# Will this change to a Trainium2 kernel pass its check?

The kernel runs 3 model parts in a row (tinystar, lstm, stablelm) on the 8 cores of one Trainium2 chip. It is written with Tile and Bass and kept as a source tree under src/, which a build step joins into one file. The check builds it, runs it in the instruction-level simulator with the race detector on, and compares the outputs with a reference. The source before the change passes.

## The change

~~~diff
--- a/src/common/warm.py
+++ b/src/common/warm.py
@@ -5,9 +5,4 @@
     if n:
         s.pe.mark(last)
         s.done(s.pe, arena.pairs[bank // 2])
-def pace(s, arena, bank, lhs, rhs, n, cycles=240):
-    for _ in range(n):
-        s.pe.wait_self()
-        s.lanes.nc.tensor.nop(cycle_cnt=cycles)
-        warm(s, arena, bank, lhs, rhs, 1)
 
--- a/src/duet.py
+++ b/src/duet.py
@@ -1,7 +1,7 @@
 from src.common import norm
 from src.common.order import Section
 from src.common.types import Act
-from src.common.warm import pace
+from src.common.warm import warm
 from src.lstm import cell, project, start, steps
 from src.lstm.config import FORGET, IN
 from src.stablelm import attend, heads, load, output
@@ -15,7 +15,8 @@
     def hidden(self, s):
         self.keys.turn(s, 20)
     def wait(self, s):
-        heads.fold(s, self.arena, self.sl, 0, 4)
+        heads.shift(s, self.arena, self.c, self.sl, 0, 4)
+        heads.fold(s, self.sl, 0)
     def hand_over(self, s, ready):
         start.turned(s, self.arena, self.c, self.ls, ready)
 class Duet:
@@ -34,14 +35,14 @@
         return lambda s: cell.drive(s, self.arena, self.ls, i, quarters, step)
     def second_drive(self, s):
         self.drive(0, range(4), (1,))(s)
-    def fold(self, s):
+    def shift(self, s):
         for n in (1, 2):
-            heads.fold(s, self.arena, self.sl, n, 3 + n)
-    def settle(self, s):
-        s.pe.wait(s.dve, s.stated)
-    def pace(self, n, bank=5, cycles=240):
+            heads.shift(s, self.arena, self.c, self.sl, n, 3 + n)
+    def fold(self, n):
+        return lambda s: heads.fold(s, self.sl, n)
+    def warm(self, n, bank=5):
         def piece(s):
-            pace(s, self.arena, bank, self.c.ident[:], self.ls.w_back[:, 0, :], n, cycles)
+            warm(s, self.arena, bank, self.c.ident[:], self.ls.w_back[:, 0, :], n)
             s.done(s.pe, self.c.ident)
         return piece
     def stored(self, *tensors):
@@ -82,23 +83,22 @@
     def finished(self, half):
         return lambda s: self.decode.finish(s, half)
     def ahead(self):
-        return {0: {FORGET: (self.fold,)}, 2: {FORGET: (self.own_rows(1),), IN: (self.first_rows(1),)}}
+        return {0: {FORGET: (self.shift, self.fold(1))}, 2: {FORGET: (self.own_rows(1),), IN: (self.first_rows(1),)}}
     def turned(self, s):
         heads.turned(s, self.arena, self.c, self.sl)
     def pieces(self):
         low, high, y0, y1 = (0, 1), (2, 3), list(self.outputs.y0.values()), self.outputs.y1
         return (
-            (self.second_drive, self.pump(3), self.settle, self.drive(1, low), self.pace(4), self.turn(4)),
-            (self.drive(1, high), self.own_inputs, self.pump(2), self.settle, self.drive(2, low), self.own_rows(0), self.first_rows(0), self.pace(3),
-             self.decode.prepare, self.turn(4)),
-            (self.pump(2), self.settle, self.drive(2, high), self.pace(5), self.turn(4)),
-            (self.turned, self.own_rows(2), self.qkv(0), self.qkv(1), self.stored(*y0[:2])),
-            (self.own_columns, self.pump(4), self.rotate, self.drive(3, low + high), self.own_rows(3), self.queries, self.scores(0), self.rows(0)),
-            (self.pump(4), self.scores(1), self.qkv(2), self.scores(2), self.rows(1), self.weigh(0), self.weigh(1), self.rows(2), self.spread(0),
-             self.own_rows(4), self.stored(*y0[2:4])),
-            (self.pump(2), self.scores(3), self.mixed(0), self.rows(3), self.spread(1), self.weigh(2), self.mixed(1), self.own_rows(5), self.weigh(3),
-             self.spread(2)),
-            (self.taken(0), self.finished(0), self.mixed(2), self.spread(3), self.own_rows(6), self.mixed(3), self.stored(*y0[4:], *y1[:2])),
+            (self.second_drive, self.pump(3), self.drive(1, low), self.warm(2), self.turn(6)),
+            (self.drive(1, high), self.own_inputs, self.pump(2), self.drive(2, low), self.own_rows(0), self.first_rows(0), self.warm(4, 7), self.decode.prepare,
+             self.turn(6)),
+            (self.pump(2), self.drive(2, high), self.drive(3, low + high), self.fold(2)),
+            (self.pump(2), self.turned, self.qkv(0), self.qkv(1), self.own_rows(2), self.stored(*y0[:2])),
+            (self.own_columns, self.pump(4), self.rotate, self.own_rows(3), self.queries, self.scores(0), self.rows(0), self.scores(1)),
+            (self.pump(3), self.scores(2), self.qkv(2), self.rows(1), self.weigh(0), self.scores(3), self.weigh(1), self.rows(2), self.spread(0),
+             self.stored(*y0[2:4])),
+            (self.pump(1), self.mixed(0), self.rows(3), self.spread(1), self.weigh(2), self.mixed(1), self.weigh(3), self.spread(2), self.own_rows(4)),
+            (self.taken(0), self.finished(0), self.mixed(2), self.spread(3), self.own_rows(5), self.mixed(3), self.stored(*y0[4:], *y1[:2])),
         )
     def sends(self):
         ls, sl, out = self.ls, self.sl, self.outputs
@@ -125,7 +125,7 @@
         with Section(lanes, "mix") as s:
             self.taken(1)(s)
             self.finished(1)(s)
-            self.own_rows(7)(s)
+            self.own_rows(6, 7)(s)
         for half in range(2):
             self.exchange.gather(sl.mixall[half][:].rearrange("p r u b -> p r (u b)"), sl.mixt[half][:].rearrange("p u b -> p (u b)"))
         output.run(lanes, arena, sl, 0)
--- a/src/lstm/cell.py
+++ b/src/lstm/cell.py
@@ -1,9 +1,10 @@
 from src.common.types import P, Act, Alu
 from src.lstm.config import CELL, FORGET, FT, IN, KT, OUT, SEQS
+PAIR = (0, 1, 0, 2)
 ORDER = (FORGET, IN, CELL, OUT)
 def gate(arena, i, t, q):
     bank = t if q in (FORGET, CELL) else 1 - t
-    return arena.bank(2 * (i % 2) + bank)[:, q * SEQS:(q + 1) * SEQS]
+    return arena.bank(2 * PAIR[i] + bank)[:, q * SEQS:(q + 1) * SEQS]
 def inner(q):
     return 1.0 if q == CELL else 0.5
 def fold(s, p):
@@ -12,7 +13,7 @@
     s.hand(s.dve, p.w_in)
 def drive(s, arena, p, i, quarters, steps=(0, 1)):
     nc = s.lanes.nc
-    s.claim(s.pe, ("gates", i % 2))
+    s.claim(s.pe, ("gates", PAIR[i]))
     for q in quarters:
         for t in steps:
             out = gate(arena, i, t, q)
@@ -20,7 +21,7 @@
                 last = nc.tensor.matmul(out, lhsT=p.w_in[:, k, q * P:(q + 1) * P], rhs=p.inputs(2 * i + t, k), start=i > 0 and q == IN and k == 0,
                                         stop=False, skip_group_check=True)
     s.pe.mark(last)
-    s.done(s.pe, p.w_in, *(p.xt[min(2 * i + t, 1)] for t in steps), arena.pairs[i % 2])
+    s.done(s.pe, p.w_in, *(p.xt[min(2 * i + t, 1)] for t in steps), arena.pairs[PAIR[i]])
 def back(s, arena, p, i, t, q, state):
     for k in range(KT):
         last = s.lanes.nc.tensor.matmul(gate(arena, i, t, q), lhsT=p.w_back[:, k, q * P:(q + 1) * P], rhs=state[:, k, :],
@@ -44,8 +45,8 @@
             s.dve.mark(nc.vector.scalar_tensor_tensor(p.prod[:, 0, :], p.gate[:, IN, :], 1.0, p.gate[:, q, :], Alu.add, Alu.mult))
             s.dve.wait_self()
             summed = s.dve.mark(nc.vector.tensor_tensor(p.prod[:, 1, :], p.prod[:, 0, :], p.prod[:, 1, :], Alu.add))
-    s.give(("gates", i % 2), s.act)
-    s.done(s.act, arena.pairs[i % 2])
+    s.give(("gates", PAIR[i]), s.act)
+    s.done(s.act, arena.pairs[PAIR[i]])
     s.act.wait(s.dve, summed)
     n = s.act.mark(nc.scalar.activation(p.prod[:, 0, :], p.prod[:, 1, :], Act.Tanh, scale=0.5))
     s.dve.wait(s.act, read[OUT])
--- a/src/lstm/steps.py
+++ b/src/lstm/steps.py
@@ -3,8 +3,8 @@
 def run(lanes, arena, c, p, n, exchange, pieces, sends, ahead):
     i, t = divmod(n, 2)
     with Section(lanes, f"step{n}") as s:
-        s.early(s.pe, arena.pairs[i % 2])
-        s.early(s.act, p.gate, p.prod, arena.pairs[i % 2])
+        s.early(s.pe, arena.pairs[cell.PAIR[i]])
+        s.early(s.act, p.gate, p.prod, arena.pairs[cell.PAIR[i]])
         s.early(s.dve, p.gate, p.prod, *p.cell, p.send[t])
         state = p.state[n - 1] if n else p.h0t
         if n == 0:
@@ -19,9 +19,10 @@
             return s.pe.mark(cell.back(s, arena, p, i, t, q, state))
         cell.advance(s, arena, p, i, t, add)
         s.give(p.w_back.name, s.pe)
-        s.done(s.pe, p.w_back, state, arena.pairs[i % 2])
+        s.done(s.pe, p.w_back, state, arena.pairs[cell.PAIR[i]])
         s.stated = s.dve.n
         s.sp.wait(s.dve, s.stated)
+        lanes.nc.sync.nop(cycle_cnt=600)
         for piece in pieces:
             piece(s)
     for send in sends[0]:
--- a/src/schedule.py
+++ b/src/schedule.py
@@ -32,7 +32,7 @@
         for load in loads:
             load.over(slots[slot])
     return [*first, *second[:3], w_back, w_in, h0a, h0b, b_in, b_out, w_own, *second[3:], c0, *values[:2], *keys[:12], *w_q, *keys[12:15], *w_v, *w_k,
-            keys[15], *values[2:8], *values[10:12], *w_o, *values[8:10], *values[12:]]
+            keys[15], *values[2:12], *w_o, *values[12:]]
 def run(tc, ins, outs):
     nc = tc.nc
     arena, lanes = Arena(nc), Lanes(tc, DMAS)
--- a/src/stablelm/attend.py
+++ b/src/stablelm/attend.py
@@ -2,7 +2,7 @@
 from src.common.types import P, Act, Alu, Axis
 from src.stablelm.config import CHUNK, E, HEADS, OWN, PARTS, PER, SCALE
 from src.stablelm.heads import regroup
-SCORES = MIX = (4, 5, 0, 1)
+SCORES = MIX = (2, 3, 0, 1)
 class Decode:
     def __init__(self, nc, arena, c, p):
         self.nc, self.arena, self.c, self.p = nc, arena, c, p
--- a/src/stablelm/heads.py
+++ b/src/stablelm/heads.py
@@ -2,9 +2,6 @@
 from src.common.types import Act, P, Alu, Axis
 from src.stablelm.config import BATCH, E, EPS, GROUPS, HEADS, KT, OWN, PER, ROT
 TURNED = (range(0, 5), range(5, 8))
-FOLD_ACT = (1, 3, 6)
-def twice(h):
-    return (*TURNED[h], *(8 + k for k in TURNED[h]))
 def statistics(s, p):
     norm.finish_stats(s, p, EPS, p.x, norm.beside(p.x[:]))
 def centre(s, p):
@@ -23,30 +20,34 @@
         s.give(("ht", h), lane)
         s.done(lane, p.ht, arena.pairs[3])
     s.done(s.pe, p.xn, c.ident, arena.pairs[3])
-def fold(s, arena, p, n, bank):
-    nc, w, cols, row = s.lanes.nc, p.w[n], slice(n * OWN, (n + 1) * OWN), slice(32, 33)
-    ps = arena.bank(bank)[row, 0:OWN]
+def shift(s, arena, c, p, n, bank):
+    nc, w = s.lanes.nc, p.w[n]
+    ps = arena.bank(bank)[:, 0:2]
     s.claim(s.pe, bank)
     s.arrived(s.pe, w)
-    for k in range(KT):
-        last = nc.tensor.matmul(ps, lhsT=p.shift[:, k:k + 1], rhs=w[:, k, :], start=k == 0, stop=k == KT - 1)
-        if k % 4 == 3:
-            read = s.pe.mark(last)
-            for i in range(k - 3, k + 1):
-                lane, gain = s.act if i % 8 in FOLD_ACT else s.dve, p.gain[:, i:i + 1]
-                lane.wait(s.pe, read)
-                if lane is s.act:
-                    lane.mark(nc.scalar.activation(w[:, i, :], w[:, i, :], Act.Identity, scale=gain))
-                else:
-                    lane.mark(nc.vector.tensor_scalar(w[:, i, :], w[:, i, :], gain, None, Alu.mult))
-    s.dve.mark(nc.vector.tensor_copy(p.bias[row, cols], ps))
+    for h in range(2):
+        for k in range(KT):
+            last = nc.tensor.matmul(ps[:, h:h + 1], lhsT=w[:, k, h * P:(h + 1) * P], rhs=p.shift[:, k:k + 1], start=k + h == 0, stop=k + h == KT,
+                                    skip_group_check=True)
+    s.give(w.name, s.pe, s.pe.mark(last))
+    s.dve.wait(s.pe, s.pe.n)
+    col = p.shifted[:, 2 * n:2 * n + 2]
+    s.give(bank, s.dve, moves.copy(s, s.dve, col, ps))
     s.dve.wait_self()
-    s.give(bank, s.dve, s.dve.mark(nc.vector.tensor_tensor(p.bias[64:65, cols], ps, p.bias[row, cols], Alu.subtract)))
-    for lane in (s.pe, s.dve):
-        s.done(lane, w, arena.pairs[bank // 2])
-    s.done(s.act, w, p.gain)
-    s.done(s.pe, p.shift)
-    s.done(s.dve, p.gain, p.bias)
+    for h in range(2):
+        out = p.bias[:, n * OWN + h * P:n * OWN + (h + 1) * P]
+        s.dve.mark(nc.vector.scalar_tensor_tensor(out, c.ident[:], col[:, h:h + 1], out, Alu.mult, Alu.add))
+    s.done(s.pe, w, p.shift, arena.pairs[bank // 2])
+    s.done(s.dve, p.bias, p.shifted, c.ident, arena.pairs[bank // 2])
+def fold(s, p, n):
+    nc, w = s.lanes.nc, p.w[n]
+    s.claim(s.act, w.name)
+    for k in range(KT // 2):
+        s.dve.wait(s.act, s.act.mark(nc.scalar.activation(w[:, k, :], w[:, k, :], Act.Identity, scale=p.gain[:, k:k + 1])))
+        high = p.gain[:, KT // 2 + k:KT // 2 + k + 1]
+        s.dve.mark(nc.vector.scalar_tensor_tensor(w[:, k, :], w[:, KT // 2 + k, :], high, w[:, k, :], Alu.mult, Alu.add))
+    for lane in (s.act, s.dve):
+        s.done(lane, w, p.gain)
 def project(s, arena, c, p, n):
     nc = s.lanes.nc
     bank, cols = 6 + n % 2, slice(n * OWN, (n + 1) * OWN)
@@ -54,8 +55,8 @@
     ps = arena.bank(bank)[:, 0:OWN]
     for h in range(2):
         s.claim(s.pe, ("ht", h))
-        for k in twice(h):
-            nc.tensor.matmul(ps, lhsT=p.ht[:, k % 8, :], rhs=p.w[n][:, k, :], start=k == 0, stop=False)
+        for k in TURNED[h]:
+            nc.tensor.matmul(ps, lhsT=p.ht[:, k, :], rhs=p.w[n][:, k, :], start=k == 0, stop=False)
     k = s.pe.mark(nc.tensor.matmul(ps, lhsT=c.ones[:, 0:P], rhs=p.bias[:, cols], start=False, stop=True))
     s.give(p.w[n].name, s.pe, k)
     lane = s.dve if n % 2 else s.act
--- a/src/stablelm/plan.py
+++ b/src/stablelm/plan.py
@@ -9,6 +9,7 @@
         self.rows = const.take("sl_rows", [2 * KT, P], BF16)
         self.gain = const.take("sl_gain", [P, KT], F32)
         self.shift = const.take("sl_shift", [P, KT], BF16)
+        self.shifted = const.take("sl_shifted", [P, 6], F32)
         self.bias = const.take("sl_bias", [P, 3 * OWN], BF16)
         self.cs16 = const.take("sl_cs16", [P, 4, ROT], BF16)
         self.cs = const.take("sl_cs", [P, 4, ROT], F32)
--- a/src/tinystar/ffn.py
+++ b/src/tinystar/ffn.py
@@ -107,13 +107,12 @@
         stream.pump(s, loads[1])
     exchange.to_peer(p.partx[:], p.part[:])
     with Section(lanes, f"down{l}") as s:
+        if wait:
+            wait(s)
         own(s, arena, c, p, l, p.x, p.hid[:, 0], downs, D, 0, stop=False)
         s.sp.wait(s.pe, s.pe.n)
         stream.pump(s, loads[2])
-        if wait:
-            wait(s)
-        else:
-            warm(s, arena, 0, c.ident[:], downs[1][:, 0, 0:512], 4)
+        warm(s, arena, 0, c.ident[:], downs[1][:, 0, 0:512], 4)
         ends = [s.pe.mark(lanes.nc.tensor.matmul(bank(arena, h), lhsT=c.ident[:], rhs=p.partx[:, part], start=False, stop=True))
                 for h, part in enumerate(PARTS)]
         s.done(s.pe, pairs[1])
~~~

## Review

Nothing has been printed so far apart from the change itself. The change moves LSTM gate banks with PAIR, splits the fold of the weights into shift and fold, and reorders pieces. Question: what do claim, give, early, done, arrived, hold and wait_self do in src/common/order.py, and what does a missing give mean to claim?

~~~text
$ cat -n src/common/order.py | sed -n '1,80p'
1	class Lane:
2	    def __init__(self, engine, sem):
3	        self.engine, self.sem, self.n, self.seen = engine, sem, 0, {}
4	    def mark(self, inst, by=1):
5	        inst.then_inc(self.sem, by)
6	        self.n += by
7	        return self.n
8	    def wait(self, other, n):
9	        if n > self.seen.get(other, 0):
10	            self.engine.wait_ge(other.sem, n)
11	            self.seen[other] = n
12	    def wait_self(self):
13	        self.wait(self, self.n)
14	class Lanes:
15	    def __init__(self, tc, dmas):
16	        nc = tc.nc
17	        self.tc, self.nc = tc, nc
18	        self.spare = [tc.alloc_semaphore(f"dma{i}") for i in range(dmas)]
19	        self.pe = Lane(nc.tensor, tc.alloc_semaphore("lane_pe"))
20	        self.act = Lane(nc.scalar, tc.alloc_semaphore("lane_act"))
21	        self.dve = Lane(nc.vector, tc.alloc_semaphore("lane_dve"))
22	        self.pool = Lane(nc.gpsimd, tc.alloc_semaphore("lane_pool"))
23	        self.sp = Lane(nc.sync, None)
24	        self.dmas = []
25	    def dma(self):
26	        lane = Lane(None, self.spare.pop(0))
27	        self.dmas.append(lane)
28	        return lane
29	class Section:
30	    def __init__(self, lanes, name):
31	        self.lanes, self.name, self.keys, self.credits, self.arrivals = lanes, name, {}, {}, {}
32	        self.ends, self.hands, self.banks = {}, [], {}
33	        self.pe, self.act, self.dve, self.pool, self.sp = lanes.pe, lanes.act, lanes.dve, lanes.pool, lanes.sp
34	    def _all(self):
35	        return [self.pe, self.act, self.dve, self.pool, self.sp, *self.lanes.dmas]
36	    def __enter__(self):
37	        for lane in self._all():
38	            lane.n, lane.seen = 0, {}
39	        self.guard = self.lanes.tc.tile_critical(name=self.name, done=self.keys)
40	        self.guard.__enter__()
41	        return self
42	    def done(self, lane, *tensors):
43	        self.banks.update({(lane, t.name): (lane.n, t) for t in tensors if t.name.startswith("banks")})
44	        self.ends.setdefault(lane, {}).update((t.name, t) for t in tensors if not t.name.startswith("banks"))
45	    def hand(self, lane, *tensors, skip=0):
46	        self.hands.append((lane, lane.n + skip, tensors))
47	    def alone(self, c, lane, *tensors):
48	        self.hand(lane, *tensors)
49	        lane.mark(lane.engine.copy(c.spark[:], c.minus_half[:]) if lane is self.act else lane.engine.engine_nop())
50	    def hold(self, lane, n, *tensors):
51	        self.hands.append((lane, n, tensors))
52	        self.early(self.sp, *tensors)
53	    def early(self, lane, *tensors):
54	        lane.engine.clobber_nop([lane.engine.lower_ap(t[:]) for t in tensors])
55	    def give(self, what, lane, n=None):
56	        self.credits.setdefault(what, []).append((lane, lane.n if n is None else n))
57	    def claim(self, lane, *what):
58	        for one in what:
59	            for other, n in self.credits.pop(one, ()):
60	                lane.wait(other, n)
61	    def arrived(self, lane, tensor):
62	        for dma, n in self.arrivals.get(tensor.name, ()):
63	            lane.wait(dma, n)
64	    def load(self, lane, out, in_, *tensors, engine=None, run=None):
65	        cap = {"max_dma_last_dim": run} if run else {}
66	        n = lane.mark((engine or self.lanes.nc.sync).dma_start(out=out, in_=in_, **cap), 16)
67	        if tensors:
68	            self.done(lane, *tensors)
69	        return n
70	    def __exit__(self, *args):
71	        if args[0] is None:
72	            for (lane, _), (n, bank) in self.banks.items():
73	                self.keys.setdefault((lane.sem, n), []).append(bank[:])
74	            for lane, n, tensors in self.hands:
75	                self.keys.setdefault((lane.sem, min(n, lane.n)), []).extend(t[:] for t in tensors)
76	            for lane in self._all():
77	                if lane.n:
78	                    self.keys.setdefault((lane.sem, lane.n), []).extend(t[:] for t in self.ends.get(lane, {}).values())
79	        return self.guard.__exit__(*args)
~~~

src/common/order.py lines 31 to 60 showed that credits live in one Section, and that claim waits only when a give stands before it; counts restart per Section. Question: in src/lstm/cell.py, which matmuls set and close a bank, and who reads the gates and gives the pair?

~~~text
$ cat -n src/lstm/cell.py | sed -n '1,70p'
1	from src.common.types import P, Act, Alu
2	from src.lstm.config import CELL, FORGET, FT, IN, KT, OUT, SEQS
3	ORDER = (FORGET, IN, CELL, OUT)
4	def gate(arena, i, t, q):
5	    bank = t if q in (FORGET, CELL) else 1 - t
6	    return arena.bank(2 * (i % 2) + bank)[:, q * SEQS:(q + 1) * SEQS]
7	def inner(q):
8	    return 1.0 if q == CELL else 0.5
9	def fold(s, p):
10	    both = p.w_in[:, 0:2, :]
11	    s.dve.mark(s.lanes.nc.vector.tensor_tensor(both, both, p.w_in[:, FT:KT, :], Alu.add))
12	    s.hand(s.dve, p.w_in)
13	def drive(s, arena, p, i, quarters, steps=(0, 1)):
14	    nc = s.lanes.nc
15	    s.claim(s.pe, ("gates", i % 2))
16	    for q in quarters:
17	        for t in steps:
18	            out = gate(arena, i, t, q)
19	            for k in range(FT):
20	                last = nc.tensor.matmul(out, lhsT=p.w_in[:, k, q * P:(q + 1) * P], rhs=p.inputs(2 * i + t, k), start=i > 0 and q == IN and k == 0,
21	                                        stop=False, skip_group_check=True)
22	    s.pe.mark(last)
23	    s.done(s.pe, p.w_in, *(p.xt[min(2 * i + t, 1)] for t in steps), arena.pairs[i % 2])
24	def back(s, arena, p, i, t, q, state):
25	    for k in range(KT):
26	        last = s.lanes.nc.tensor.matmul(gate(arena, i, t, q), lhsT=p.w_back[:, k, q * P:(q + 1) * P], rhs=state[:, k, :],
27	                                        start=i + t == 0 and q in (FORGET, IN) and k == 0, stop=k == KT - 1, skip_group_check=True)
28	    return last
29	def advance(s, arena, p, i, t, add):
30	    nc = s.lanes.nc
31	    old, new = p.cell[t], p.cell[1 - t]
32	    over = {CELL: FORGET, OUT: IN}
33	    read = {}
34	    for q in ORDER:
35	        if q in over:
36	            s.pe.wait(s.act, read[over[q]])
37	        s.act.wait(s.pe, add(q))
38	        read[q] = s.act.mark(nc.scalar.activation(p.gate[:, q, :], gate(arena, i, t, q), Act.Tanh, bias=p.b_gate[:, q:q + 1], scale=inner(q)))
39	        if q == IN:
40	            s.dve.wait(s.act, read[FORGET])
41	            s.dve.mark(nc.vector.scalar_tensor_tensor(p.prod[:, 1, :], p.gate[:, FORGET, :], 1.0, old[:], Alu.add, Alu.mult))
42	        if q == CELL:
43	            s.dve.wait(s.act, read[q])
44	            s.dve.mark(nc.vector.scalar_tensor_tensor(p.prod[:, 0, :], p.gate[:, IN, :], 1.0, p.gate[:, q, :], Alu.add, Alu.mult))
45	            s.dve.wait_self()
46	            summed = s.dve.mark(nc.vector.tensor_tensor(p.prod[:, 1, :], p.prod[:, 0, :], p.prod[:, 1, :], Alu.add))
47	    s.give(("gates", i % 2), s.act)
48	    s.done(s.act, arena.pairs[i % 2])
49	    s.act.wait(s.dve, summed)
50	    n = s.act.mark(nc.scalar.activation(p.prod[:, 0, :], p.prod[:, 1, :], Act.Tanh, scale=0.5))
51	    s.dve.wait(s.act, read[OUT])
52	    s.dve.mark(nc.vector.tensor_scalar(p.gate[:, OUT, :], p.gate[:, OUT, :], 0.5, 0.5, Alu.mult, Alu.add))
53	    s.dve.wait_self()
54	    s.dve.mark(nc.vector.tensor_scalar(new[:], p.prod[:, 1, :], 0.5, None, Alu.mult))
55	    s.dve.wait(s.act, n)
56	    s.hand(s.act, p.gate, p.prod)
57	    s.done(s.act, p.b_gate)
58	    s.dve.mark(nc.vector.tensor_tensor(p.send[t][:], p.gate[:, OUT, :], p.prod[:, 0, :], Alu.mult))
59	    s.hand(s.dve, p.send[t])
60	    s.hand(s.dve, p.gate, p.prod, *p.cell, skip=1)
~~~

src/lstm/cell.py lines 15, 20 and 47 showed the start flag on the IN quarter, the claim of the gates and the give by ACT. The hazards opened so far are sharing of banks 4 and 5 in steps 2 to 7, and sharing of banks 0 to 3 with scores and mixes. Question: which claims, waits and readers stand in the first half of src/stablelm/attend.py?

~~~text
$ cat -n src/stablelm/attend.py | sed -n '1,76p'
1	from src.common import moves
2	from src.common.types import P, Act, Alu, Axis
3	from src.stablelm.config import CHUNK, E, HEADS, OWN, PARTS, PER, SCALE
4	from src.stablelm.heads import regroup
5	SCORES = MIX = (4, 5, 0, 1)
6	class Decode:
7	    def __init__(self, nc, arena, c, p):
8	        self.nc, self.arena, self.c, self.p = nc, arena, c, p
9	        self.counts = {}
10	    def note(self, s, lane, *key):
11	        self.counts.setdefault((s, *key), []).append((lane, lane.n))
12	    def follow(self, s, lane, *key):
13	        for other, n in self.counts.get((s, *key), ()):
14	            lane.wait(other, n)
15	    def prepare(self, s):
16	        for t in (self.p.qx, *self.p.px):
17	            out = t[:].rearrange("p a b c -> p (a b c)").rearrange("p (a n) -> p a n", n=2 * P)
18	            zero = self.c.ones[:].unsqueeze(1).to_broadcast([P, out.shape[1], 2 * P])
19	            s.act.mark(self.nc.scalar.activation(out, zero, Act.Copy, scale=0.0))
20	        s.done(s.act, self.p.qx, self.c.ones, *self.p.px)
21	    def scores(self, s, g):
22	        nc, p, bank = self.nc, self.p, SCORES[g]
23	        s.claim(s.pe, bank, ("gates", bank // 2))
24	        ps = self.arena.bank(bank)[:, 0:P].rearrange("p (h b) -> p h b", b=PER)
25	        for keys in p.keys[PARTS * g:PARTS * (g + 1)]:
26	            s.claim(s.pe, ("turned", keys.name))
27	        self.follow(s, s.pe, "queries")
28	        for b in range(g * PER, (g + 1) * PER):
29	            keys = p.keys[b // CHUNK]
30	            for t in range(2):
31	                last = nc.tensor.matmul(ps[:, :, b % PER], lhsT=keys[:, b % CHUNK, :, t], rhs=p.qx[:, t, :, b], start=b % PER + t == 0,
32	                                        stop=b % PER + t == PER, skip_group_check=True)
33	        s.pe.mark(last)
34	        self.note(s, s.pe, "scored", g)
35	        for keys in p.keys[PARTS * g:PARTS * (g + 1)]:
36	            s.give(keys.name, s.pe)
37	        s.done(s.pe, p.qx, self.arena.pairs[bank // 2], *p.keys[PARTS * g:PARTS * (g + 1)])
38	    def turned_scores(self, g):
39	        return self.arena.bank(SCORES[g])[:, P:2 * P]
40	    def rows(self, s, *groups):
41	        p, counts = self.p, []
42	        for g in groups:
43	            self.follow(s, s.act, "scored", g)
44	            counts.append(moves.copy(s, s.act, p.scores[:, g, :], self.arena.bank(SCORES[g])[:, 0:P]))
45	            s.done(s.act, p.scores, self.arena.pairs[SCORES[g] // 2])
46	        for g, n in zip(groups, counts):
47	            s.pe.wait(s.act, n)
48	            s.pe.mark(self.nc.tensor.transpose(self.turned_scores(g), p.scores[:, g, :], self.c.ident32[:]))
49	            self.note(s, s.pe, "rows", g)
50	            s.done(s.pe, p.scores, self.arena.pairs[SCORES[g] // 2], self.c.ident32)
51	    def weigh(self, s, g):
52	        nc, p, pair = self.nc, self.p, self.arena.pairs[SCORES[g] // 2]
53	        col = lambda i: p.stat[:, i, g:g + 1]
54	        self.follow(s, s.dve, "rows", g)
55	        s.dve.mark(nc.vector.reduce_max(col(1), self.turned_scores(g), axis=Axis.X))
56	        s.dve.wait_self()
57	        n = s.dve.mark(nc.vector.tensor_scalar(col(1), col(1), col(0), -SCALE, Alu.max, Alu.mult))
58	        s.act.wait(s.dve, n)
59	        s.act.mark(nc.scalar.activation(p.weights[:, g, :], self.turned_scores(g), Act.Exp, bias=col(1), scale=SCALE, accum_out=col(3)))
60	        s.act.mark(nc.scalar.activation(col(2), col(0), Act.Exp, bias=col(1), scale=SCALE))
61	        s.give(SCORES[g], s.act)
62	        self.note(s, s.act, "weighed", g)
63	        s.done(s.dve, p.stat, pair)
64	        s.done(s.act, p.stat, p.weights, pair)
65	    def spread(self, s, g):
66	        nc, p = self.nc, self.p
67	        col = lambda i: p.stat[:, i, g:g + 1]
68	        self.follow(s, s.dve, "weighed", g)
69	        s.dve.mark(nc.vector.tensor_tensor(col(4), col(3), col(2), Alu.add))
70	        s.dve.wait_self()
71	        s.dve.mark(nc.vector.reciprocal(col(4), col(4)))
72	        s.dve.wait_self()
73	        s.dve.mark(nc.vector.tensor_scalar(p.weights[:, g, :], p.weights[:, g, :], col(4), None, Alu.mult))
74	        s.dve.mark(nc.vector.tensor_tensor(col(5), col(2), col(4), Alu.mult))
75	        s.dve.wait_self()
76	        s.dve.mark(nc.vector.transpose(p.back[:, g, :], p.weights[:, g, :]))
~~~

The change now lays SCORES and MIX of groups 0 and 1 in banks 2 and 3. Question: in lines 77 to 150, does the write to bank 2 + half wait for every reader of the mix in banks 2 and 3?

~~~text
$ cat -n src/stablelm/attend.py | sed -n '77,150p'
77	        s.dve.wait_self()
78	        src = p.back[:, g, :].rearrange("p (r s b) -> p r s b", r=2, s=2)
79	        out = p.px[g][:].rearrange("p r (h s) b -> p h r s b", s=2)
80	        s.act.wait(s.dve, s.dve.n)
81	        for h in range(HEADS):
82	            rows = slice(h * PER, (h + 1) * PER)
83	            moves.copy(s, s.dve if h < 2 else s.act, out[rows, h], src[rows])
84	        for lane in (s.act, s.dve):
85	            self.note(s, lane, "spread", g)
86	            s.done(lane, p.stat, p.weights, p.back, p.px[g])
87	    def mix(self, s, g):
88	        nc, p, bank = self.nc, self.p, MIX[g]
89	        s.claim(s.pe, bank)
90	        self.follow(s, s.pe, "spread", g)
91	        ps = self.arena.bank(bank)[:, 0:8 * PER]
92	        for b in range(g * PER, (g + 1) * PER):
93	            values, at = p.values[b // CHUNK], b % PER * 8
94	            s.arrived(s.pe, values)
95	            for pair in range(2):
96	                last = nc.tensor.matmul(ps[:, at:at + 8], lhsT=values[:, b % CHUNK, pair * P:(pair + 1) * P], rhs=p.px[g][:, pair, :, b % PER],
97	                                        start=at == 0 and pair == 0, stop=b % PER == PER - 1 and pair == 1, skip_group_check=True)
98	        s.pe.mark(last)
99	        self.note(s, s.pe, "mixed", g)
100	        s.done(s.pe, p.px[g], self.arena.pairs[bank // 2], *p.values[PARTS * g:PARTS * (g + 1)])
101	    def take(self, s, g):
102	        p, pair = self.p, self.arena.pairs[MIX[g] // 2]
103	        src = self.arena.bank(MIX[g])[:, 0:8 * PER].rearrange("p (b h s) -> p s h b", h=HEADS, s=2)
104	        for t, lane in enumerate((s.act, s.dve)):
105	            rows = slice(t * E, (t + 1) * E)
106	            self.follow(s, lane, "mixed", g)
107	            moves.copy(s, lane, p.m1[rows, :, g * PER:(g + 1) * PER], src[rows, t])
108	            self.note(s, lane, "taken", g)
109	            s.give(MIX[g], lane)
110	            s.done(lane, p.m1, pair)
111	    def new_weights(self, s, half):
112	        rows = slice(half * 64, half * 64 + 64)
113	        for g in (2 * half, 2 * half + 1):
114	            self.follow(s, s.dve, "spread", g)
115	        s.dve.wait_self()
116	        s.claim(s.pe, 6)
117	        s.give(6, s.dve, regroup(s, self.p, self.arena.bank(6), self.p.stat[:, 5, :], self.p.stat[:, 6, :], half, rows))
118	    def finish(self, s, half):
119	        nc, p = self.nc, self.p
120	        rows = slice(half * 64, half * 64 + 64)
121	        for g in (2 * half, 2 * half + 1):
122	            self.follow(s, s.pe, "taken", g)
123	        s.claim(s.pe, 2 + half)
124	        ps = self.arena.bank(2 + half)[rows, 0:OWN]
125	        for h in range(HEADS):
126	            last = nc.tensor.matmul(ps[:, h * E:(h + 1) * E], lhsT=p.m1[:, h, rows], rhs=p.stack[:], start=h == 0, stop=h == 3, skip_group_check=True)
127	        n = s.pe.mark(last)
128	        s.done(s.pe, self.arena.pairs[1])
129	        heads = lambda t: t.rearrange("p (h e) -> p h e", e=E)
130	        new = heads(p.qkv[rows, 2 * OWN:])
131	        s.claim(s.dve, "qkv")
132	        s.dve.wait_self()
133	        s.dve.mark(nc.vector.tensor_tensor(heads(p.mix32[rows, :]), new, p.stat[rows, 6, :].unsqueeze(2).to_broadcast([64, HEADS, E]), Alu.mult))
134	        s.dve.wait_self()
135	        s.dve.wait(s.pe, n)
136	        n = s.dve.mark(nc.vector.tensor_tensor(p.mixb[rows, :], p.mix32[rows, :], ps, Alu.add))
137	        s.done(s.dve, self.arena.pairs[1])
138	        s.claim(s.pe, 7)
139	        s.pe.wait(s.dve, n)
140	        out = self.arena.bank16(7)[:, 0:P]
141	        n = moves.turn(s, self.c, out, [p.mixb[rows, u * P:(u + 1) * P] for u in range(2)], rows)
142	        s.give(7, s.dve, moves.copy_after(s, s.dve, p.mixt[half][:].rearrange("p u b -> p (u b)"), out, (s.pe, n)))
143	        s.done(s.pe, p.m1, p.stack, p.mixb, self.c.ident, self.arena.pairs[3])
144	        s.alone(self.c, s.dve, p.mixt[half])
145	        s.done(s.dve, p.mix32, p.mixb, p.stat, p.qkv, self.arena.pairs[3])
~~~

src/stablelm/attend.py lines 121 to 123 showed finish follows both takes before it writes bank 2 + half; bank 0 and 1 reuse is guarded by claim of ("gates", 0) at line 23. The new shift reads and rewrites all rows of p.bias in the 256 columns of its n. Question: what do heads.py lines 1 to 75 do with p.bias, and what else names w?

~~~text
$ cat -n src/stablelm/heads.py | sed -n '1,76p'
1	from src.common import moves, norm
2	from src.common.types import Act, P, Alu, Axis
3	from src.stablelm.config import BATCH, E, EPS, GROUPS, HEADS, KT, OWN, PER, ROT
4	TURNED = (range(0, 5), range(5, 8))
5	FOLD_ACT = (1, 3, 6)
6	def twice(h):
7	    return (*TURNED[h], *(8 + k for k in TURNED[h]))
8	def statistics(s, p):
9	    norm.finish_stats(s, p, EPS, p.x, norm.beside(p.x[:]))
10	def centre(s, p):
11	    out, x = p.xn[:].rearrange("p (r n) -> p r n", n=P), norm.features(p.x[:])
12	    ready = [norm.centre(s, out[:, 4 * h:4 * h + 4], x[:, 4 * h:4 * h + 4], p) for h in range(2)]
13	    s.done(s.dve, p.mv, p.rstd, p.xn, p.x)
14	    return max(ready)
15	def turned(s, arena, c, p):
16	    for h, lane in enumerate((s.dve, s.act)):
17	        tiles = TURNED[h]
18	        s.claim(s.pe, 6 + h)
19	        n = moves.turn(s, c, arena.bank16(6 + h), [p.xn[:, k * P:(k + 1) * P] for k in tiles])
20	        out = p.ht[:, tiles[0]:tiles[-1] + 1, :].rearrange("p k b -> p (k b)")
21	        moves.copy_after(s, lane, out, arena.bank16(6 + h)[:, 0:len(tiles) * P], (s.pe, n))
22	        s.give(6 + h, lane)
23	        s.give(("ht", h), lane)
24	        s.done(lane, p.ht, arena.pairs[3])
25	    s.done(s.pe, p.xn, c.ident, arena.pairs[3])
26	def fold(s, arena, p, n, bank):
27	    nc, w, cols, row = s.lanes.nc, p.w[n], slice(n * OWN, (n + 1) * OWN), slice(32, 33)
28	    ps = arena.bank(bank)[row, 0:OWN]
29	    s.claim(s.pe, bank)
30	    s.arrived(s.pe, w)
31	    for k in range(KT):
32	        last = nc.tensor.matmul(ps, lhsT=p.shift[:, k:k + 1], rhs=w[:, k, :], start=k == 0, stop=k == KT - 1)
33	        if k % 4 == 3:
34	            read = s.pe.mark(last)
35	            for i in range(k - 3, k + 1):
36	                lane, gain = s.act if i % 8 in FOLD_ACT else s.dve, p.gain[:, i:i + 1]
37	                lane.wait(s.pe, read)
38	                if lane is s.act:
39	                    lane.mark(nc.scalar.activation(w[:, i, :], w[:, i, :], Act.Identity, scale=gain))
40	                else:
41	                    lane.mark(nc.vector.tensor_scalar(w[:, i, :], w[:, i, :], gain, None, Alu.mult))
42	    s.dve.mark(nc.vector.tensor_copy(p.bias[row, cols], ps))
43	    s.dve.wait_self()
44	    s.give(bank, s.dve, s.dve.mark(nc.vector.tensor_tensor(p.bias[64:65, cols], ps, p.bias[row, cols], Alu.subtract)))
45	    for lane in (s.pe, s.dve):
46	        s.done(lane, w, arena.pairs[bank // 2])
47	    s.done(s.act, w, p.gain)
48	    s.done(s.pe, p.shift)
49	    s.done(s.dve, p.gain, p.bias)
50	def project(s, arena, c, p, n):
51	    nc = s.lanes.nc
52	    bank, cols = 6 + n % 2, slice(n * OWN, (n + 1) * OWN)
53	    s.claim(s.pe, bank)
54	    ps = arena.bank(bank)[:, 0:OWN]
55	    for h in range(2):
56	        s.claim(s.pe, ("ht", h))
57	        for k in twice(h):
58	            nc.tensor.matmul(ps, lhsT=p.ht[:, k % 8, :], rhs=p.w[n][:, k, :], start=k == 0, stop=False)
59	    k = s.pe.mark(nc.tensor.matmul(ps, lhsT=c.ones[:, 0:P], rhs=p.bias[:, cols], start=False, stop=True))
60	    s.give(p.w[n].name, s.pe, k)
61	    lane = s.dve if n % 2 else s.act
62	    s.give(bank, lane, moves.copy_after(s, lane, p.qkv[:, cols], ps, (s.pe, k)))
63	    s.give("qkv", lane)
64	    s.hand(s.pe, p.ht)
65	    s.done(s.pe, p.w[n], p.bias, c.ones, arena.pairs[3])
66	    s.done(lane, p.qkv, arena.pairs[3])
67	def rotate(s, p):
68	    nc = s.lanes.nc
69	    x = p.qkv[:, 0:2 * OWN].rearrange("p (h t r) -> p h t r", h=2 * HEADS, r=ROT)[:, :, 0:2, :]
70	    a, b = (p.rot[:, i, :].rearrange("p (h t r) -> p h t r", t=2, r=ROT) for i in range(2))
71	    s.claim(s.dve, "qkv")
72	    s.dve.wait_self()
73	    s.dve.mark(nc.vector.tensor_tensor(a, x, p.cs[:, 0:2, :].unsqueeze(1).to_broadcast([P, 2 * HEADS, 2, ROT]), Alu.mult))
74	    for t in range(2):
75	        one = p.cs[:, 2 + t:3 + t, :].to_broadcast([P, 2 * HEADS, ROT])
76	        s.dve.mark(nc.vector.tensor_tensor(b[:, :, t, :], x[:, :, 1 - t, :], one, Alu.mult))
~~~

heads.py line 59 sums all rows of sl_bias. Question: in src/schedule.py, what does Consts receive, and how are slots, loads and the load list laid out for the pumps?

~~~text
$ cat -n src/schedule.py | sed -n '1,80p'
1	from src.common.arena import Arena
2	from src.common.consts import Consts
3	from src.common.exchange import Exchange
4	from src.common.order import Lanes
5	from src.common.stream import RING, Stream, split
6	from src.duet import Duet, Early
7	from src.outputs import Outputs
8	from src.lstm import load as lstm_load
9	from src.lstm.config import STEPS
10	from src.lstm.plan import Plan as LstmPlan
11	from src.stablelm import load as stablelm_load
12	from src.stablelm.keys import Keys
13	from src.stablelm.plan import Plan as StablelmPlan
14	from src.tinystar import layers as tinystar
15	from src.tinystar import load as tinystar_load
16	from src.tinystar.plan import Plan as TinystarPlan
17	SENDS = 2 + 2 * 2 + 2 + STEPS + 6 + 1 + STEPS // 2 + 2 + 2 + 1
18	DMAS = RING + 5
19	def all_loads(ins, c, ts, ls, sl):
20	    first, second = tinystar_load.loads(ins, ts, 0), tinystar_load.loads(ins, ts, 1)
21	    keys = stablelm_load.cache(sl.raw, ins["stablelm_k_past"], lambda out, src: split(out, src, 4))
22	    values = stablelm_load.cache(sl.values, ins["stablelm_v_past"], lambda out, src: split(out, src, 4))
23	    w_q, w_k, w_v, w_o = stablelm_load.weights(ins, sl)
24	    slots = ts.slots.tensors
25	    for i, load in enumerate(values[12:]):
26	        load.over(sl.keys[i])
27	    for i, slot in ((0, 5), (2, 2), (4, 3), (6, 4)):
28	        for load in values[i:i + 2]:
29	            load.over(slots[slot])
30	    w_back, w_in, h0a, h0b, c0, b_in, b_out, w_own = lstm_load.loads(ins, c, ls)
31	    for slot, loads in ((0, w_q), (1, w_k), (6, (c0, *w_v))):
32	        for load in loads:
33	            load.over(slots[slot])
34	    return [*first, *second[:3], w_back, w_in, h0a, h0b, b_in, b_out, w_own, *second[3:], c0, *values[:2], *keys[:12], *w_q, *keys[12:15], *w_v, *w_k,
35	            keys[15], *values[2:8], *values[10:12], *w_o, *values[8:10], *values[12:]]
36	def run(tc, ins, outs):
37	    nc = tc.nc
38	    arena, lanes = Arena(nc), Lanes(tc, DMAS)
39	    ts, ls, sl = TinystarPlan(arena), LstmPlan(arena), StablelmPlan(arena)
40	    stream = Stream(lanes)
41	    def first(s, c):
42	        tinystar_load.first(s, ins, c, ts, lanes.dma())
43	    c = Consts(lanes, arena, first, (*ts.rows, ls.b_out, sl.bias))
44	    outputs = Outputs(nc, outs, c.pid)
45	    stream.add(all_loads(ins, c, ts, ls, sl))
46	    keys, vectors = Keys(sl), [lanes.dma() for _ in range(2)]
47	    buffers = [*(t[:] for t in (*ts.kvall, *ts.htx, ts.partx, *ls.xt, *ls.state, sl.x, *sl.mixall, *sl.y2all)), *outputs.buffers()]
48	    with Exchange(tc, SENDS, buffers) as exchange:
49	        tinystar.run(lanes, arena, c, ts, stream, exchange, ins, vectors, ls.y0, Early(lanes, arena, c, ls, sl, keys, ins, vectors[1]))
50	        Duet(lanes, arena, c, ls, sl, keys, stream, exchange).run(outputs)
~~~

Question: in src/common/stream.py, which waits does a pump put before a load over used memory?

~~~text
$ cat -n src/common/stream.py | sed -n '1,75p'
1	RING = 10
2	RUN, LONG = 512, 1536
3	def split(out, in_, n):
4	    return [(out[:, i:i + n], in_[:, i:i + n]) for i in range(0, out.shape[1], n)]
5	class Load:
6	    def __init__(self, tensor, *copies, run=None):
7	        self.tensor, self.copies, self.names, self.run = tensor, copies, [tensor.name], run
8	    def over(self, *tensors):
9	        self.names += [t.name for t in tensors]
10	        return self
11	class Slots:
12	    def __init__(self, tensors):
13	        self.tensors, self.put, self.got = tensors, 0, 0
14	    def free(self, s, *tensors):
15	        s.hand(s.pe, *tensors)
16	        for t in tensors:
17	            s.give(t.name, s.pe)
18	    def load(self, view, run=RUN):
19	        self.put += 1
20	        t = self.tensors[(self.put - 1) % len(self.tensors)]
21	        return Load(t, *split(t[:], view, 1 if run == RUN else 2), run=run)
22	    def halves(self, low, high, run=RUN):
23	        load, n = self.load(low), 1 if run == RUN else 2
24	        half = load.tensor.shape[0] // 2
25	        return Load(load.tensor, *split(load.tensor[0:half], low, n), *split(load.tensor[half:], high, n), run=run)
26	    def take(self):
27	        self.got += 1
28	        return self.tensors[(self.got - 1) % len(self.tensors)]
29	class Stream:
30	    def __init__(self, lanes):
31	        self.lanes = lanes
32	        self.rings = [lanes.dma() for i in range(RING)]
33	        self.loads, self.sent = [], 0
34	    def add(self, loads):
35	        self.loads += loads
36	    def pump(self, s, n=1):
37	        for load in self.loads[self.sent:self.sent + n]:
38	            lane = self.rings[self.sent % RING]
39	            s.sp.wait(lane, lane.n)
40	            s.claim(s.sp, *load.names)
41	            for out, in_ in load.copies:
42	                s.load(lane, out, in_, run=load.run)
43	            s.hand(lane, load.tensor)
44	            s.arrivals.setdefault(load.tensor.name, []).append((lane, lane.n))
45	            self.sent += 1
~~~

The diff of src/duet.py adds pump(2) in step 3 and takes one load each from steps 5 and 6; values[8:10] now stand before w_o, and lines 27 to 29 put only values[0:8] over slots. Question: in src/stablelm/plan.py, over which memory do values[8:10] and w lie?

~~~text
$ cat -n src/stablelm/plan.py | sed -n '1,75p'
1	from src.common.types import BF16, F32, P
2	from src.common.norm import STATS
3	from src.stablelm.config import BATCH, CHUNK, GROUPS, HALF, HEADS, KT, OWN, PER, ROT, RUN
4	KB = 1024
5	VALUES = (("ring", 45 * KB), ("ring", 18 * KB), ("ring", 27 * KB), ("ring", 36 * KB), ("raw", 0), ("ring", 0), ("keys", 0), ("keys", 8 * KB))
6	class Plan:
7	    def __init__(self, arena):
8	        const = arena.region("const", skip=14 * KB + 512)
9	        self.rows = const.take("sl_rows", [2 * KT, P], BF16)
10	        self.gain = const.take("sl_gain", [P, KT], F32)
11	        self.shift = const.take("sl_shift", [P, KT], BF16)
12	        self.bias = const.take("sl_bias", [P, 3 * OWN], BF16)
13	        self.cs16 = const.take("sl_cs16", [P, 4, ROT], BF16)
14	        self.cs = const.take("sl_cs", [P, 4, ROT], F32)
15	        self.stack = const.take("sl_stack", [P, OWN // HEADS], BF16)
16	        self.place = const.take("sl_place", [P, PER], F32)
17	        self.quarter = const.take("sl_quarter", [P, GROUPS], F32)
18	        self.w = [arena.region("ring", skip=skip * KB).take(f"sl_w{n}", [P, KT, OWN], BF16) for n, skip in (("q", 0), ("k", 9), ("v", 54))]
19	        self.w_o = arena.region("ring", skip=9 * KB).take("sl_w_o", [P, KT, OWN], BF16)
20	        keys = arena.region("keys")
21	        self.keys = [keys.take(f"sl_k{i}", [P, CHUNK, P, 2], BF16) for i in range(BATCH // CHUNK)]
22	        keys = arena.region("keys", skip=P)
23	        self.raw = [keys.take(f"sl_raw{i}", [P, CHUNK, RUN], BF16) for i in range(BATCH // CHUNK)]
24	        places = [(name, skip + at) for name, skip in VALUES for at in (0, 4 * KB)]
25	        self.values = [arena.region(name, skip=skip).take(f"sl_v{i}", [P, CHUNK, RUN], BF16) for i, (name, skip) in enumerate(places)]
26	        early = arena.region("act")
27	        self.x = early.take("sl_x", [P, 8, P // 2 + STATS], F32)
28	        self.xown = early.take("sl_xown", [P, OWN], BF16)
29	        self.mv = early.take("sl_mv", [P, 2], F32)
30	        self.rstd = early.take("sl_rstd", [P, 1], F32)
31	        self.stat = early.take("sl_stat", [P, 8, GROUPS], F32)
32	        self.ht = arena.region("act", skip=26112).take("sl_ht", [P, KT // 2, P], BF16)
33	        early = arena.region("act", skip=26112 + 4 * KB)
34	        self.qkv = early.take("sl_qkv", [P, 3 * OWN], F32)
35	        self.rot = early.take("sl_rot", [P, 2, 8 * 2 * ROT], F32)
36	        self.qd = early.take("sl_qd", [P, OWN], BF16)
37	        self.qx = early.take("sl_qx", [P, 2, HEADS, BATCH], BF16)
38	        assert early.at <= arena.region("act", skip=36 * KB).at
39	        late = arena.region("act", skip=8 * KB)
40	        self.y2all = [late.take(f"sl_y2all{i}", [P, 8, OWN], BF16) for i in range(2)]
41	        self.xn = arena.region("act", skip=43904).take("sl_xn", [P, HALF], BF16)
42	        dead = arena.region("const", skip=2 * KB)
43	        self.scores = dead.take("sl_scores", [P, GROUPS, P], F32)
44	        self.back = dead.take("sl_back", [P, GROUPS, P], BF16)
45	        self.weights = dead.take("sl_weights", [P, GROUPS, P], BF16)
46	        self.px = [dead.take(f"sl_px{g}", [P, 2, 8, PER], BF16) for g in range(GROUPS)]
47	        self.conv = dead.take("sl_conv", [P, 2, P], F32)
48	        assert dead.at <= arena.region("const", skip=11 * KB).at
49	        late = arena.region("act", skip=16 * KB)
50	        self.m1 = late.take("sl_m1", [P, HEADS, P], BF16)
51	        self.mix32 = late.take("sl_mix32", [P, OWN], F32)
52	        self.mixb = late.take("sl_mixb", [P, OWN], BF16)
53	        self.mixt = [late.take(f"sl_mixt{i}", [P, 2, P // 2], BF16) for i in range(2)]
54	        self.y2 = [late.take(f"sl_y2{i}", [P, OWN], BF16) for i in range(2)]
55	        late = arena.region("act", skip=3 * KB)
56	        self.mixall = [late.take(f"sl_mixall{i}", [P, 8, 2, P // 2], BF16) for i in range(2)]
~~~

src/schedule.py line 43 passes sl.bias to Consts, whose work is not printed yet. Question: does src/common/consts.py zero the whole of sl_bias?

~~~text
$ cat -n src/common/consts.py | sed -n '1,70p'
1	import concourse.bass as bass
2	from src.common.order import Section
3	from src.common.types import BF16, F32, P, Act, Alu
4	class Consts:
5	    def __init__(self, lanes, arena, first, rows):
6	        nc = lanes.nc
7	        region = arena.region("const")
8	        self.ident = region.take("ident", [P, P], BF16)
9	        self.ones = region.take("ones", [P, 2 * P], BF16)
10	        self.core = region.take("core_col", [P, 1], F32)
11	        self.minus_half = region.take("minus_half", [P, 1], F32)
12	        ident32 = self.ident32 = region.take("ident32", [P, P], F32)
13	        self.count = count = region.take("count8", [P, 8], F32)
14	        self.pid = nc.partition_id()
15	        self.spark = region.take("spark", [P, 1], F32)
16	        self.loaded = lanes.dma()
17	        with Section(lanes, "consts") as s:
18	            first(s, self)
19	            s.pool.mark(nc.gpsimd.iota(count[:], [[1, 8]], base=0, channel_multiplier=0, allow_small_or_imprecise_dtypes=True))
20	            n = s.pool.mark(nc.gpsimd.memset(ident32[:], 0.0))
21	            s.pool.wait(s.pool, n)
22	            made = s.pool.mark(nc.gpsimd.affine_select(ident32[:], ident32[:], [[-1, P]], Alu.not_equal, 1.0, base=0, channel_multiplier=1))
23	            s.dve.mark(nc.vector.memset(self.ones[:], 1.0))
24	            n = s.dve.mark(nc.vector.memset(self.minus_half[:], -0.5))
25	            s.act.wait(s.dve, n)
26	            self.table(s, Act.Exp)
27	            for t in rows:
28	                s.dve.mark(nc.vector.memset(t[:], 0.0))
29	            s.dve.wait(s.pool, made)
30	            s.dve.mark(nc.vector.tensor_copy(self.ident[:], ident32[:]))
31	            s.done(s.pool, count, ident32)
32	            s.done(s.dve, self.ident, self.ones, self.minus_half, ident32, *rows)
33	    def load_core(self, s):
34	        return s.load(self.loaded, self.core[:], self.count[:, bass.ds(self.pid, 1)], self.core, self.count)
35	    def table(self, s, function):
36	        s.act.mark(s.lanes.nc.scalar.activation(self.spark[:], self.minus_half[:], function))
37	        s.done(s.act, self.spark, self.minus_half)
~~~

src/common/stream.py lines 36 to 45 claim names per section, and src/stablelm/plan.py line 5 puts values 8 and 9 at bytes 0 and 4 KB of region raw, 10 and 11 over w_q, and line 19 w_o over w_k. Question: which tiles of the LSTM lie in which region and at which offset in src/lstm/plan.py?

~~~text
$ cat -n src/lstm/plan.py | sed -n '1,60p'
1	from src.common.types import BF16, F32, P
2	from src.common.norm import STATS
3	from src.lstm.config import AHEAD, FT, HID, KT, PER, SEQS, STEPS
4	class Plan:
5	    def inputs(self, n, k):
6	        src = self.xt[0] if n == 0 else self.xt[1]
7	        return src[:].rearrange("p r (n f b) -> p n f r b", f=FT, b=PER)[:, max(n - 1, 0), k]
8	    def __init__(self, arena):
9	        early = arena.region("act", skip=3072)
10	        self.xt = [early.take(f"ls_xt{i}", [P, 8, n * FT * PER], BF16) for i, n in enumerate(AHEAD)]
11	        act = arena.region("act", skip=12 * 1024)
12	        self.state = [act.take(f"ls_state{i}", [P, KT, SEQS], BF16) for i in range(STEPS)]
13	        h0t = act.at
14	        self.h0t = act.take("ls_h0t", [P, KT, SEQS], BF16)
15	        self.xown = arena.place("ls_xown", [P, STEPS, SEQS], BF16, h0t)
16	        act = arena.region("act", skip=36 * 1024)
17	        self.send = [act.take(f"ls_send{i}", [P, SEQS], BF16) for i in range(2)]
18	        self.cell = [act.take(f"ls_cell{i}", [P, SEQS], F32) for i in range(2)]
19	        self.gate = act.take("ls_gate", [P, 4, SEQS], F32)
20	        self.prod = act.take("ls_prod", [P, 2, SEQS], F32)
21	        self.xsend = act.take("ls_xsend", [P, STEPS, FT, PER], BF16)
22	        self.y1 = [act.take(f"ls_y1{i}", [SEQS, 2, P], BF16) for i in range(4)]
23	        self.y0 = arena.region("act", skip=46080).take("y0", [P, FT * P], BF16)
24	        const = arena.region("const", skip=11 * 1024)
25	        self.w_own = const.take("ls_w_own", [P, KT, P], BF16)
26	        self.b_out = const.take("ls_b_out", [P, P], BF16)
27	        self.b_in = const.take("ls_b_in", [4, P], BF16)
28	        self.b_gate = const.take("ls_b_gate", [P, 4], F32)
29	        self.natural = const.take("ls_natural", [SEQS, SEQS], BF16)
30	        raw = arena.region("raw")
31	        self.w_in = raw.take("ls_w_in", [P, KT, 4 * P], BF16)
32	        self.w_back = raw.take("ls_w_back", [P, KT, 4 * P], BF16)
33	        keys = arena.region("keys", skip=60 * 1024 + P)
34	        self.h0 = [keys.take(f"ls_h0{i}", [SEQS, HID // 2], BF16) for i in range(2)]
35	        late = arena.region("ring", skip=62 * 1024)
36	        self.c0 = late.take("ls_c0", [SEQS, P], BF16)
37	        self.first = late.take("ls_first", [P, P // 2 + STATS], F32)
~~~

src/lstm/plan.py lines 30 to 32 answer for region raw: w_in lies at 0 to 8 KB, where v8 and v9 load; the new drive(3) stands in step 2 and their pump in step 3. own_rows(4) to (6) move one section later. Question: in src/lstm/project.py, what do rows and first_rows write and read?

~~~text
$ cat -n src/lstm/project.py | sed -n '1,50p'
1	import concourse.bass as bass
2	from src.common import moves
3	from src.common.norm import beside, features
4	from src.common.types import P
5	from src.lstm.config import AHEAD, FT, KT, PER, SEQS
6	FIRST = (slice(0, SEQS), slice(SEQS, P))
7	def own_columns(s, c, p, lane):
8	    copy = s.lanes.nc.scalar.copy if lane is s.act else s.lanes.nc.vector.tensor_copy
9	    for i, n in enumerate(AHEAD):
10	        src = p.xt[i][:].rearrange("p r (n f b) -> p n f r b", f=FT, b=PER)[:, :, bass.ds(c.pid % FT, 1)]
11	        out = p.xown[:, i:i + n, :].rearrange("p n (f r b) -> p n f r b", f=1, r=8)
12	        lane.mark(copy(out, src))
13	    lane.mark(copy(p.natural[:].rearrange("p (b r) -> p r b", r=8), c.ident[0:SEQS, 0:SEQS].rearrange("p (r b) -> p r b", r=8)))
14	    s.give(p.xown.name, lane)
15	    s.hand(lane, p.xown, p.natural)
16	    s.done(lane, c.ident, *p.xt)
17	def rows(s, arena, c, p, n, bank, lane):
18	    nc, i, t = s.lanes.nc, *divmod(n, 2)
19	    ps = arena.bank(bank)[0:SEQS, 0:P]
20	    s.claim(s.pe, bank, p.xown.name)
21	    for k in range(KT):
22	        nc.tensor.matmul(ps, lhsT=p.state[n][:, k, :], rhs=p.w_own[:, k, :], start=k == 0, stop=False)
23	    nc.tensor.matmul(ps, lhsT=p.xown[:, n, :], rhs=c.ident[:], start=False, stop=False)
24	    k = s.pe.mark(nc.tensor.matmul(ps, lhsT=c.ones[:, 0:SEQS], rhs=p.b_out[:], start=False, stop=True))
25	    s.done(s.pe, p.w_own, p.state[n], p.xown, p.b_out, c.ident, c.ones, arena.pairs[bank // 2])
26	    k = moves.copy_after(s, lane, p.y1[i][:, t, :], ps, (s.pe, k))
27	    s.give(bank, lane, k)
28	    s.give(("rows", n), lane, k)
29	    s.hand(lane, p.y1[i])
30	    s.done(lane, arena.pairs[bank // 2])
31	def first_rows(s, arena, p, n, bank):
32	    nc, part = s.lanes.nc, FIRST[n]
33	    ps = arena.bank(bank)[part, 0:P]
34	    s.claim(s.pe, bank, ("rows", n))
35	    n = s.pe.mark(nc.tensor.matmul(ps, lhsT=p.natural[:, 0:part.stop - part.start], rhs=p.y1[0][:, n, :], start=True, stop=True))
36	    out = p.first[part, :]
37	    s.give(bank, s.dve, moves.copy_after(s, s.dve, features(out), ps, (s.pe, n)))
38	    s.dve.wait_self()
39	    s.dve.mark(nc.vector.bn_stats(beside(out), features(out)))
40	    s.hand(s.pe, p.y1[0])
41	    s.done(s.pe, p.natural, arena.pairs[bank // 2])
42	    s.hand(s.dve, p.first)
43	    s.done(s.dve, arena.pairs[bank // 2])
~~~

The states lie from act 12 KB and m1, mix32 and mixb from act 16 KB, so the later own_rows need exact sizes. Question: what are KT and SEQS in the configs?

~~~text
$ grep -rnE '^[A-Z, ]+ = [^a-z]*$' src
src/outputs.py:4:TOKENS = ((0, 1), (2, 3), (4,), (5,), (6,), (7,))
src/tinystar/config.py:1:LAYERS = 2
src/tinystar/config.py:2:TOKENS, D, HEADS, E, FFN = 1024, 768, 12, 64, 3072
src/tinystar/config.py:3:KT = D // 128
src/tinystar/config.py:4:UT = FFN // 2 // 128
src/tinystar/config.py:5:BLOCKS = UT // KT
src/tinystar/config.py:7:SCALE = 0.125
src/tinystar/config.py:9:JT = 8
src/tinystar/config.py:11:GROUPS, PER = 3, 4
src/tinystar/config.py:12:ROWS = 32
src/tinystar/config.py:14:VECTORS = 49
src/tinystar/attend.py:6:FIRST = {3: 0, 2: 6, 1: 2, 0: 2}
src/tinystar/attend.py:7:LATER = {3: 0, 1: 2, 2: 0, 0: 2}
src/tinystar/attend.py:8:UNITS = ((6, 7), (4, 5), (3,), (2,), (1,), (0,))
src/schedule.py:17:SENDS = 2 + 2 * 2 + 2 + STEPS + 6 + 1 + STEPS // 2 + 2 + 2 + 1
src/schedule.py:18:DMAS = RING + 5
src/common/norm.py:4:STATS = 6
src/common/arena.py:2:KB = 1024
src/common/arena.py:3:SIZES = {F32: 4, BF16: 2, U8: 1}
src/common/arena.py:4:REGIONS = {
src/common/arena.py:11:END = 160 * KB + 47616 + 128
src/common/stream.py:1:RING = 10
src/common/stream.py:2:RUN, LONG = 512, 1536
src/common/exchange.py:4:NODE = 128
src/common/types.py:4:CORES = 8
src/common/types.py:5:P = 128
src/lstm/config.py:1:STEPS, SEQS, HID = 8, 96, 1024
src/lstm/config.py:2:KT = HID // 128
src/lstm/config.py:3:FT = 6
src/lstm/config.py:6:AHEAD = (1, STEPS - 1)
src/lstm/cell.py:3:ORDER = (FORGET, IN, CELL, OUT)
src/build.py:155:LOADED = {}
src/stablelm/config.py:1:BATCH, D, HEADS, E, PAST = 128, 2048, 4, 64, 128
src/stablelm/config.py:2:HALF = D // 2
src/stablelm/config.py:3:KT = D // 128
src/stablelm/config.py:4:OWN = HEADS * E
src/stablelm/config.py:5:RUN = 4 * E
src/stablelm/config.py:6:GROUPS, PER = 4, 32
src/stablelm/config.py:7:CHUNK = 8
src/stablelm/config.py:8:PARTS = PER // CHUNK
(45 lines in all)
~~~

src/lstm/config.py gives KT 8, SEQS 96, so a state takes 8 x 96 x 2 = 1536 bytes; state 4 begins at 12288 + 4 x 1536 = 18432, where mixb begins in step 7, after own_rows(4) in step 6. Does the check agree that the moved accesses stay ordered?

## Verdict

1. Gates of i=3 move from pair 1 to pair 2 (banks 4, 5), driven in step 2. Shift uses that pair in the last down section and in step 0, warm in step 0; the new warm(4, 7), heads.turned and project use banks 6 and 7. Scores and mixes use banks 2, 3, 0, 1. attend.py line 23 claims ("gates", 0) in step 5, and finish follows both takes at line 122.
2. Values 8 and 9 load in step 3 over w_in (raw, 0 to 8 KB). Its last reader, drive(3), now stands in step 2 and hands w_in over in done. Values 10, 11 and w_o load in step 4, after qkv(0) and qkv(1).
3. own_rows(4) reads state 4 (act 18432) in step 6, before mixb is written there in step 7. State 5 begins at 19968, beyond mixt.
4. Shift reads all of sl_bias: consts.py line 28 zeroes it. For w[0] and w[1], which are shifted and folded in one Section, fold's ACT claims PE's last read of w; w[2] is shifted in step 0 and folded in step 2, so that order crosses sections. DVE waits for ACT at each k. Halves of w may be summed, since ht[k % 8] served both.
5. Weighing most: waits across sections now rest on Tile (scores(1) to rows(1)), and bf16 rounding of w and bias. Tile's source and the tolerance were not read, so both remain open; mixed(1) to take(1) already crosses sections. Likely both hold.

Forecast: passes.

## The check

~~~text
tile_stack_tinystar_lstm_stablelm.py: 35 modules, 1791 lines
Relative error of output 0 in the simulator: 4.566e-03
Relative error of output 1 in the simulator: 4.889e-03
Relative error of output 2 in the simulator: 6.002e-03
1 passed
~~~

## What the pass rests on

The check answered that the changed kernel passes, with relative errors of 4.566e-03, 4.889e-03 and 6.002e-03, so the rounding of w and bias is tolerated. The patch removes the ACT claim in heads.fold. Does the race detector then see ACT rewriting w while PE still reads it in shift?

In src/stablelm/heads.py the new fold writes the lower half of w in place on ACT. Its claim of w.name takes the count that shift gave away for PE after the last matmul that reads w. For w[0] in the last down section and w[1] in step 0, shift and fold share a Section, so this claim orders them. Without it ACT scales w[:, 0, :] while the 32 matmuls of shift still read w. The race detector should report a data race on sl_wq, from the down section.

~~~diff
--- a/src/stablelm/heads.py
+++ b/src/stablelm/heads.py
@@ -41,7 +41,6 @@
     s.done(s.dve, p.bias, p.shifted, c.ident, arena.pairs[bank // 2])
 def fold(s, p, n):
     nc, w = s.lanes.nc, p.w[n]
-    s.claim(s.act, w.name)
     for k in range(KT // 2):
         s.dve.wait(s.act, s.act.mark(nc.scalar.activation(w[:, k, :], w[:, k, :], Act.Identity, scale=p.gain[:, k:k + 1])))
         high = p.gain[:, KT // 2 + k:KT // 2 + k + 1]
~~~

Data race: the race detector should raise RaceCondition on sl_wq, between the ACT activation in heads.fold and a PE matmul in heads.shift, in the last down section.

~~~text
tile_stack_tinystar_lstm_stablelm.py: 35 modules, 1790 lines
E   concourse.bass_interp.WorkerRaceCondition: Worker process crashed during simulation: 3 (exit code 1)
E   Worker 3 raised bass_rust.RaceCondition: Single-core race (core 2)
E   READ(timed_kernel/sl_wq_189) without proper synchronization with prior op WRITE(timed_kernel/sl_wq_189) which is Activation instruction #159, but this READ is only synchronized with Activation instructions through #158.
E   Prior Instruction I-2793 : ACT Activation wait:S[dma6]>=128 out=[dt.bfloat16@timed_kernel/sl_wq_189_set:[[4096, 128], [1, 256]]] in=[dt.bfloat16@timed_kernel/sl_wq_189_set:[[4096, 128], [1, 256]], 0, dt.float32@timed_kernel/sl_gain_180_set:[[16, 128], [1, 1]], 0] func=ActivationFunctionType.Identity  update:S[lane_act]++1 layer=timed_kernel
E   Current Instruction I-2756 :  PE Matmult wait:S[dma0]>=224 out=[dt.float32@banks45_set:[[1024, 128], [1, 1]]] in=[dt.bfloat16@timed_kernel/sl_shift_181_set:[[16, 128], [1, 1]], dt.bfloat16@timed_kernel/sl_wq_189_set:[[4096, 128], [1, 128]]] start_tensor_calc=True stop_tensor_calc=False tile_size=(128, 128) tile_position=(0, 0)  layer=timed_kernel
E   Prior WRITE AP: PhysicalAccessPattern(ap=[[4096, 128], [1, 256]], offset=0, dtype=dt.bfloat16, dynamic_ap_info=None, memref='timed_kernel/sl_wq_189', memsetref='timed_kernel/sl_wq_189_set', shape_register=None, bass_ap=None)
E   Current READ AP: PhysicalAccessPattern(ap=[[4096, 128], [1, 128]], offset=0, dtype=dt.bfloat16, dynamic_ap_info=None, memref='timed_kernel/sl_wq_189', memsetref='timed_kernel/sl_wq_189_set', shape_register=None, bass_ap=None)
E   Shadow view of prior WRITE:955
E   Shadow view of current READ:115
E   Prior Instruction Traceback:
E     File "test_sim_stack_tinystar_lstm_stablelm.py", line 1161, in test_tile_stack_tinystar_lstm_stablelm
E       _rtest()
E     File "test_sim_stack_tinystar_lstm_stablelm.py", line 867, in test_tile_stack_tinystar_lstm_stablelm
E       _ret = tile_stack_tinystar_lstm_stablelm_kernel(tc, ins, outs)
E     File "src/main.py:10, in tile_stack_tinystar_lstm_stablelm_kernel
E       schedule__run(tc, ins, outs)
E     File "src/schedule.py:49, in schedule__run
E       tinystar_layers__run(lanes, arena, c, ts, stream, exchange, ins, vectors, ls.y0, duet__Early(lanes, arena, c, ls, sl, keys, ins, vectors[1]))
E     File "src/tinystar/layers.py:15, in tinystar_layers__run
E       tinystar_ffn__run(lanes, arena, c, p, l, stream, exchange, (2, 5, 2), beside.hidden, y, beside.wait, beside.hand_over)
E     File "src/tinystar/ffn.py:111, in tinystar_ffn__run
E       wait(s)
E     File "src/duet.py:19, in wait
E       stablelm_heads__fold(s, self.sl, 0)
E     File "src/stablelm/heads.py:45, in stablelm_heads__fold
E       s.dve.wait(s.act, s.act.mark(nc.scalar.activation(w[:, k, :], w[:, k, :], common_types__Act.Identity, scale=p.gain[:, k:k + 1])))
E   Current Instruction Traceback:
E     File "test_sim_stack_tinystar_lstm_stablelm.py", line 1161, in test_tile_stack_tinystar_lstm_stablelm
E       _rtest()
E     File "test_sim_stack_tinystar_lstm_stablelm.py", line 867, in test_tile_stack_tinystar_lstm_stablelm
E       _ret = tile_stack_tinystar_lstm_stablelm_kernel(tc, ins, outs)
E     File "src/main.py:10, in tile_stack_tinystar_lstm_stablelm_kernel
E       schedule__run(tc, ins, outs)
E     File "src/schedule.py:49, in schedule__run
E       tinystar_layers__run(lanes, arena, c, ts, stream, exchange, ins, vectors, ls.y0, duet__Early(lanes, arena, c, ls, sl, keys, ins, vectors[1]))
E     File "src/tinystar/layers.py:15, in tinystar_layers__run
E       tinystar_ffn__run(lanes, arena, c, p, l, stream, exchange, (2, 5, 2), beside.hidden, y, beside.wait, beside.hand_over)
E     File "src/tinystar/ffn.py:111, in tinystar_ffn__run
E       wait(s)
E     File "src/duet.py:18, in wait
E       stablelm_heads__shift(s, self.arena, self.c, self.sl, 0, 4)
E     File "src/stablelm/heads.py:30, in stablelm_heads__shift
E       last = nc.tensor.matmul(ps[:, h:h + 1], lhsT=w[:, k, h * common_types__P:(h + 1) * common_types__P], rhs=p.shift[:, k:k + 1], start=k + h == 0, stop=k + h == stablelm_config__KT,
E   caused by RuntimeError: in instruction I-2756: OpDebugInfo(OpDebugInfoData { op_name: None, tensorizer_id: None, filename: Some("tile_stack_tinystar_lstm_stablelm.py"), lineno: Some(549), bass_funcname: Some("stablelm_heads__shift"), kernel_name: Some("test_tile_stack_tinystar_lstm_stablelm:timed_kernel"), 
1 failed
~~~

## Why

In src/stablelm/heads.py, shift gives w.name with the PE count marked after its last matmul, and fold claims it on ACT before scaling w in place. The changed kernel passed with this claim. Without it, the race detector raised RaceCondition on sl_wq between fold's ACT activation and shift's PE matmul, called from wait at src/tinystar/ffn.py line 111. That isolates the claim for w[0] only. The gates of i=3 in pair 2, the earlier load of values 8 and 9 over w_in, and the order between sections are covered only together, by the passing run.

For w[0], in the source before the change and in the version that passed, the in-place scaling on ACT waited for a PE count marked after the matmuls that read the rewritten part, and the run without that wait failed.

Read before the verdict: src/common/order.py:1-80, src/lstm/cell.py:1-70, src/stablelm/attend.py:1-76, src/stablelm/attend.py:77-150, src/stablelm/heads.py:1-76, src/schedule.py:1-80, src/common/stream.py:1-75, src/stablelm/plan.py:1-75, src/common/consts.py:1-70, src/lstm/plan.py:1-60, src/lstm/project.py:1-50.
